# Will this change to a Trainium2 kernel pass its check?

The kernel runs 3 model parts in a row (vitl, musicgen, llama1b) on the 8 cores of one Trainium2 chip. It is written with Tile and Bass and kept as a source tree under src/, which a build step joins into one file. The check builds it, runs it in the instruction-level simulator with the race detector on, and compares the outputs with a reference. The source before the change passes.

## The change

~~~diff
--- a/src/common/exchange.py
+++ b/src/common/exchange.py
@@ -15,7 +15,8 @@
         self._arrives(slot, inc, out)
     def gather(self, slot, part, out, hold=False):
         flat = out[:].rearrange("p r j i -> p r (j i)") if len(out.shape) == 4 else out[:]
-        inc = self.cc.remote_dma_broadcast_einops(flat, part[:], remote_sem=self.cc.sems[slot], repeat="R p f -> S p R f")
+        part = part[:].rearrange("p a f -> p (a f)") if len(part.shape) == 3 else part[:]
+        inc = self.cc.remote_dma_broadcast_einops(flat, part, remote_sem=self.cc.sems[slot], repeat="R p f -> S p R f")
         if hold:
             return lambda: self.cc.wait_inc(self.cc.sems[slot], inc, acquire=[out[:]], block_collective=True)
         self._arrives(slot, inc, out)
--- a/src/common/stream.py
+++ b/src/common/stream.py
@@ -1,26 +1,24 @@
 RING = 24
 RUN = 1024
+DEPTH = 2
 class Stream:
     def __init__(self, core):
         self.core, self.next = core, 0
         self.ring = [core.tc.alloc_semaphore(f"load{i}") for i in range(RING)]
-    def pump(self, loads, name, behind=(), together=False):
+    def pump(self, loads, name):
         nc, tc = self.core.nc, self.core.tc
-        if behind:
-            with self.core.section(f"{name}_behind") as s:
-                nc.sync.keepalive_nop([nc.sync.lower_ap(t[:]) for t in behind])
-                s.sp(nc.sync.nop())
-                s.until(s.sp, *behind)
-        done, groups = {}, [loads] if behind or together else [[load] for load in loads]
+        done, under_way, raised = {}, [], {}
         with tc.tile_critical(name=name, done=done):
-            for group in groups:
-                sem, raised = self.ring[self.next % RING], 0
-                self.next += 1
-                for tensor, source in group:
-                    for dst, src in in_runs(tensor, source):
-                        nc.sync.dma_start(out=dst, in_=src).then_inc(sem, 16)
-                        raised += 16
-                done[(sem, raised)] = [t[:] for t in self.core.tensors_of(*(tensor for tensor, _ in group))]
+            for tensor, source in loads:
+                for dst, src in in_runs(tensor, source):
+                    sem = self.ring[self.next % RING]
+                    self.next += 1
+                    if len(under_way) == DEPTH:
+                        nc.sync.wait_ge(*under_way.pop(0))
+                    nc.sync.dma_start(out=dst, in_=src).then_inc(sem, 16)
+                    raised[sem] = raised.get(sem, 0) + 16
+                    under_way.append((sem, raised[sem]))
+                    done[(sem, raised[sem])] = [t[:] for t in self.core.tensors_of(tensor)]
 def behind_own(w):
     return w.rearrange("(q p e) c -> p q (e c)", q=4, e=2)
 def in_runs(tensor, src):
@@ -29,6 +27,8 @@
         dst = dst.rearrange("p (q e) c -> p q (e c)", e=2)
     if len(dst.shape) == 2:
         return [(dst, src)]
-    cols = dst.shape[2]
-    return [(dst[:, :, at : at + RUN], src[:, :, at : at + RUN]) for at in range(0, cols, RUN)] if cols > RUN else [(dst, src)]
+    rows, cols = dst.shape[1:]
+    step = max(1, 1024 // cols)
+    part = lambda x, j, at: x[:, j : min(j + step, rows), at : min(at + RUN, cols)]
+    return [(part(dst, j, at), part(src, j, at)) for j in range(0, rows, step) for at in range(0, cols, RUN)]
 
--- a/src/llama1b/down.py
+++ b/src/llama1b/down.py
@@ -34,7 +34,7 @@
         for i in range(4):
             ins = nc.tensor.matmul(bank[QUAD * i : QUAD * i + QUAD, COLS], lhsT=k.consts.sel12[:], rhs=p.recv[q][:, quarter(i)], start=False, stop=True)
         nc.scalar.wait_ge(s.pe.sem, s.pe(ins))
-        s.act(nc.scalar.activation(out=p.y[q][:], in_=bank[:, COLS], func=F.Copy))
+        s.act(nc.scalar.activation(out=p.y[:, q, :], in_=bank[:, COLS], func=F.Copy))
         s.until(s.pe, p.recv[q], k.consts.sel12, k.consts.pick, top)
-        s.until(s.act, p.y[q], bank)
+        s.until(s.act, p.y, bank)
 
--- a/src/llama1b/plan.py
+++ b/src/llama1b/plan.py
@@ -12,7 +12,7 @@
         many = lambda n, name, *spec: [hid(f"{name}{i}", *spec) for i in range(n)]
         self.hidT = many(4, "hidT", [128, 2, ROWS])
         self.g, self.u, self.act = (many(2, name, [128, 2, ROWS], F32) for name in ("g", "u", "act"))
-        self.y = many(2, "y", [128, 256])
+        self.y = hid("y", [128, 2, 256])
         self.odd = hid("odd", [128, ROWS])
         self.square, self.root = hid("square", [128, 8, ROWS]), hid("root", [ROWS, 2], F32)
         self.parts, self.scale = hid("parts", [ROWS, 2, ROWS]), hid("scale", [128, ROWS], F32)
@@ -21,7 +21,7 @@
         self.xT = a.place("hT", "l_xT", [128, 8, 8, 12], BF16, at=0)
         w = k.half[0]
         self.send, self.recv = w.send, w.recv
-        self.all = [a.place("all", f"l_all{q}", [128, 8, 256], BF16) for q in (0, 1)]
+        self.all = a.place("all", "l_all", [128, 8, 512], BF16)
         g = self.ins["g_m"]
         self.gains = [("g0", g[0:1024]), ("g1", g[1024:2048])]
     def wide(self, name):
--- a/src/llama1b/rows.py
+++ b/src/llama1b/rows.py
@@ -14,9 +14,9 @@
                                             in1=by_tile, op=A.mult))
             s.ends(s.dve, p.xg[a])
         s.until(s.dve, p.xT, k.first.wide)
-def scale(k, p):
-    nc, bank, r, eye = k.nc, k.banks[7], p.root, k.consts.ident[0:ROWS, 0:ROWS]
-    with k.section("llama_scale") as s:
+def root(k, p):
+    nc, bank, r = k.nc, k.banks[7], p.root
+    with k.section("llama_root") as s:
         nc.tensor.wait_ge(s.act.sem, s.act(nc.scalar.activation(out=p.square[:].rearrange("p j (r u) -> p r j u", r=8), in_=p.xT[:], func=F.Square)))
         for j in range(8):
             ins = nc.tensor.matmul(bank[0:ROWS, 0:1], lhsT=p.square[:, j, :], rhs=k.consts.full[:, 0:1], start=j == 0, stop=j == 7)
@@ -28,7 +28,9 @@
         s.until(s.pe, p.square, k.consts.full)
         s.until(s.dve, bank)
         s.until(s.pool, k.consts.power, r)
-    with k.section("llama_spread") as s:
+def scale(k, p):
+    nc, bank, r, eye = k.nc, k.banks[7], p.root, k.consts.ident[0:ROWS, 0:ROWS]
+    with k.section("llama_scale") as s:
         nc.vector.wait_ge(s.dve.sem, s.dve(nc.vector.tensor_scalar(out=p.parts[:, 0, :], in0=eye, scalar1=r[:, 1:2], scalar2=None, op0=A.mult)))
         n = s.dve(nc.vector.scalar_tensor_tensor(out=p.parts[:, 1, :], in0=eye, scalar=r[:, 1:2], in1=p.parts[:, 0, :], op0=A.mult, op1=A.subtract))
         nc.tensor.wait_ge(s.dve.sem, n)
--- a/src/musicgen/plan.py
+++ b/src/musicgen/plan.py
@@ -22,7 +22,7 @@
         i = self.ins
         t = lambda n: behind_own(i[n][:, :])
         source = lambda n: i[n][:, :].rearrange("(p j) e -> p j e", j=6)
-        first = [(self.mem, i["mem"][:, :]), (self.ck, source("w_ck")), (self.cv, source("w_cv")),
-                 (self.wq, t("w_q")), (self.wk, t("w_k")), (self.wv, t("w_v")), (self.wo, i["w_o"][:, :]), (self.cq, t("w_cq")), (self.co, i["w_co"][:, :])]
-        return first, [(self.up, t("w_up"))], [(self.down, i["w_down"][:, :].rearrange("(m p) e -> p m e", p=128))]
+        return [(self.mem, i["mem"][:, :]), (self.ck, source("w_ck")), (self.cv, source("w_cv")),
+                (self.wq, t("w_q")), (self.wk, t("w_k")), (self.wv, t("w_v")), (self.wo, i["w_o"][:, :]), (self.cq, t("w_cq")), (self.co, i["w_co"][:, :]),
+                (self.up, t("w_up")), (self.down, i["w_down"][:, :].rearrange("(m p) e -> p m e", p=128))]
 
--- a/src/schedule.py
+++ b/src/schedule.py
@@ -25,9 +25,9 @@
 E = mybir.EngineType
 def store(engine, out, rows, n):
     for q in range(4):
-        engine.dma_start(out=out[:, 256 * q : 256 * q + 256].rearrange("(r i) f -> i r f", i=n), in_=rows[32 * q : 32 * q + n, :, :])
+        engine.dma_start(out=out[:, 256 * q : 256 * q + 256].rearrange("(r i) f -> i r f", i=n), in_=rows[32 * q : 32 * q + n])
 def store_half(k, out, h, rows):
-    store(k.nc.sync, out[192 * h : 192 * h + 192, :], rows, 24)
+    store(k.nc.sync, out[192 * h : 192 * h + 192, :], rows[:], 24)
 def run(tc, ins, outs):
     k = Core(tc, ins, outs)
     k.stream = Stream(k)
@@ -35,7 +35,7 @@
     v, m, l = VitlPlan(k), MgPlan(k), LlamaPlan(k)
     k.first, k.gains = Gains(k, "first", [*v.first, *l.gains]), Gains(k, "gains", [*v.gains, *m.gains])
     k.filler = m.wo[:, 0:512]
-    k.x = Exchange(k, [l.xT, *l.all, *(t for w in k.half for t in (*w.recv, w.hT, w.rows, w.rows1))])
+    k.x = Exchange(k, [l.xT, l.all, *(t for w in k.half for t in (*w.recv, w.hT, w.rows, w.rows1))])
     with tc.manual_schedule(engines={E.Activation, E.DVE, E.Pool, E.SP}):
         stages(k, v, m, l, outs)
     k.x.close()
@@ -52,8 +52,10 @@
     v.cols.load(k.nc.scalar)
     vitl_enter.load_biases(k, v)
     consts.build(k)
-    mine, (early, _, _) = v.loads(), m.loads()
-    k.stream.pump(mine[:5], "vitl_load")
+    mine, theirs, last = v.loads(), m.loads(), l.loads()
+    k.stream.pump(mine[:3], "vitl_load")
+    k.gains.load(k.nc.sync)
+    k.stream.pump([*mine[3:], *theirs[:9], *last[:4], *theirs[9:], *last[4:8]], "load")
     consts.preload(k, F.Exp)
     vitl_enter.scales(k, v)
     k.first.spread(7)
@@ -65,14 +67,11 @@
     v.cols.spread(6)
     consts.fill(k, 7, 1, v.wk[:, 0:4, :])
     vitl_enter.heads(k, v, 0)
-    k.stream.pump(k.gains.loads(), "gain_load", behind=[first.hT])
-    k.stream.pump([*mine[5:], *early[:6]], "load0", behind=[second.hT])
     vitl_enter.heads(k, v, 1)
 def vitl(k, v, m, l, merging):
     x, (first, second) = k.x, k.half
     own = [vitl_own.attention(k, v, h) for h in (0, 1)]
     out = [vitl_own.result(k, v, h) for h in (0, 1)]
-    loads, (early, _, _) = l.loads(), m.loads()
     vitl_attn.peaks(k, v, 0)
     consts.fill(k, 8, 4, v.wk[:, 0:4, :])
     vitl_attn.divide(k, v, 0)
@@ -106,7 +105,6 @@
     own[1].open()
     consts.fill(k, 8, 2, v.wo[:, 0:512])
     vitl_mlp.up(k, v, 0, (0, 1, 2))
-    k.stream.pump([*early[6:], *loads[0:2]], "load1", behind=[first.hT])
     own[1].sums()
     vitl_mlp.up(k, v, 0, (3,))
     own[1].scales()
@@ -123,6 +121,7 @@
     mg_prepare.source_flip(k, m)
     mg_prepare.scale(k, m, "wk", "g_a", range(4, 8))
     mg_prepare.source(k, m)
+    k.stream.pump(l.loads()[8:], "down_load")
     mg_prepare.scale(k, m, "wv", "g_a", range(4))
     consts.fill(k, 4, 3, v.wo[:, 0:512])
     out[0].sums()
@@ -143,9 +142,7 @@
     own = [mg_own.attention(k, h, v.y[h]) for h in (0, 1)]
     cross = [mg_own.cross(k, h) for h in (0, 1)]
     result = mg_own.result(k, 0)
-    loads, (_, up, down) = l.loads(), m.loads()
     mg_attn.heads(k, m, 0)
-    k.stream.pump(loads[2:5], "load2", behind=[first.hT])
     mg_attn.peaks(k, m, 0)
     consts.fill(k, 5, 7)
     mg_attn.divide(k, m, 0)
@@ -176,7 +173,6 @@
     mg_attn.peaks(k, m, 1)
     mg_attn.divide(k, m, 1)
     mg_cross.query(k, m, 0)
-    k.stream.pump([*up, *down, *loads[5:6]], "load3", behind=[first.hT])
     k.pool_after(first.hT)
     seen = x.gather(6, v.y[0], first.rows, hold=True)
     mg_attn.turn(k, m, 1)
@@ -212,7 +208,6 @@
     consts.preload(k, F.Gelu_apprx_tanh)
     consts.fill(k, 3, 3)
     mg_mlp.up(k, m, 0)
-    k.stream.pump(loads[6:8], "load4", behind=[first.hT])
     seen()
     mg_mlp.down(k, m, 0)
     x.scatter_half(first)
@@ -230,19 +225,20 @@
     mg_cross.weigh(k, m, 1)
     mg_cross.project(k, m, 1)
     x.scatter_half(second)
+    consts.fill(k, 4, 2)
 def llama1b(k, v, m, l, merging, outs):
     x, (first, second) = k.x, k.half
-    loads, cross, result = l.loads(), mg_own.cross(k, 1), mg_own.result(k, 1)
+    cross, result = mg_own.cross(k, 1), mg_own.result(k, 1)
     llama_rows.gain(k, l)
     llama_gate.gate(k, l, 0)
-    k.stream.pump(loads[8:12], "load5", behind=[l.xT])
+    llama_rows.root(k, l)
+    llama_gate.gate(k, l, 1)
     llama_rows.scale(k, l)
-    llama_gate.gate(k, l, 1)
     consts.preload(k, F.Silu)
     llama_gate.hidden(k, l, 0)
-    cross.open()
     llama_gate.gate(k, l, 2)
     llama_gate.hidden(k, l, 1)
+    cross.open()
     cross.sums()
     llama_gate.gate(k, l, 3)
     llama_gate.hidden(k, l, 2)
@@ -252,14 +248,13 @@
     llama_down.down(k, l, (0, 1))
     cross.leave()
     x.normed(second)
+    cross.low()
     seen = x.gather(7, v.y[1], second.rows, hold=True)
-    cross.low()
-    consts.preload(k, F.Gelu_apprx_tanh)
-    llama_down.down(k, l, (2,))
-    mg_mlp.up(k, m, 1)
-    llama_down.down(k, l, (3,))
+    llama_down.down(k, l, (2, 3))
     for q in (0, 1):
         x.scatter(q, l.send[q], l.recv[q])
+    consts.preload(k, F.Gelu_apprx_tanh)
+    mg_mlp.up(k, m, 1)
     mg_mlp.down(k, m, 1)
     seen()
     x.scatter_half(second)
@@ -267,12 +262,11 @@
     for w in k.half:
         store_half(k, outs[0], w.h, w.rows)
     store_half(k, outs[1], 0, first.rows1)
-    llama_down.own(k, l, 0)
-    x.gather(4, l.y[0], l.all[0])
-    llama_down.own(k, l, 1)
-    x.gather(5, l.y[1], l.all[1])
-    store(k.nc.sync, outs[2][:, 0:1024], l.all[0], 12)
-    store(k.nc.scalar, outs[2][:, 1024:2048], l.all[1], 12)
+    for q in (0, 1):
+        llama_down.own(k, l, q)
+    x.gather(4, l.y, l.all)
+    for q, engine in enumerate((k.nc.sync, k.nc.scalar)):
+        store(engine, outs[2][:, 1024 * q : 1024 * q + 1024], l.all[:, :, 256 * q : 256 * q + 256], 12)
     result.open()
     result.sums()
     x.gather(7, second.top, second.rows1)
~~~

## Review

The diff calls k.gains.load(k.nc.sync) where the old code pumped k.gains.loads(), and it drops pump's behind waits and its together argument. Which lines of src/ define or call Gains, loads, load, pump, together and behind, and does any caller still pass a dropped argument?

~~~text
$ grep -rnE 'Gains|\.loads\(|def loads?\(|\.load\(|pump\(|together|behind=|load_semaphore|\.gains|k\.first\b' src
src/vitl/plan.py:21:        self.gains = [("vitl_g_m", i["g_m"][:]), ("vitl_b_m", i["b_m"][:])]
src/vitl/plan.py:25:    def loads(self):
src/vitl/enter.py:5:def load(k, p):
src/vitl/enter.py:42:    wide = lambda name: k.first[name].unsqueeze(2).broadcast_to([128, 8, OWN])
src/vitl/enter.py:51:        gain = k.first["g_a"].rearrange("p (q e) -> p e q", e=2).unsqueeze(3).broadcast_to([128, 2, 4, OWN])
src/vitl/enter.py:56:        s.until(s.dve, p.xown[h], m.rs, p.scaled[h], k.first.wide, bank, w.yT)
src/musicgen/plan.py:20:        self.gains = [(n, self.ins[n][:]) for n in ("g_a", "b_a", "g_c", "b_c", "g_m", "b_m")]
src/musicgen/plan.py:21:    def loads(self):
src/schedule.py:7:from src.common.vectors import Gains
src/schedule.py:36:    k.first, k.gains = Gains(k, "first", [*v.first, *l.gains]), Gains(k, "gains", [*v.gains, *m.gains])
src/schedule.py:50:    vitl_enter.load(k, v)
src/schedule.py:51:    k.first.load(k.nc.scalar)
src/schedule.py:52:    v.cols.load(k.nc.scalar)
src/schedule.py:55:    mine, (early, _, _) = v.loads(), m.loads()
src/schedule.py:56:    k.stream.pump(mine[:5], "vitl_load")
src/schedule.py:59:    k.first.spread(7)
src/schedule.py:68:    k.stream.pump(k.gains.loads(), "gain_load", behind=[first.hT])
src/schedule.py:69:    k.stream.pump([*mine[5:], *early[:6]], "load0", behind=[second.hT])
src/schedule.py:75:    loads, (early, _, _) = l.loads(), m.loads()
src/schedule.py:85:    k.gains.spread(3)
src/schedule.py:109:    k.stream.pump([*early[6:], *loads[0:2]], "load1", behind=[first.hT])
src/schedule.py:146:    loads, (_, up, down) = l.loads(), m.loads()
src/schedule.py:148:    k.stream.pump(loads[2:5], "load2", behind=[first.hT])
src/schedule.py:179:    k.stream.pump([*up, *down, *loads[5:6]], "load3", behind=[first.hT])
src/schedule.py:215:    k.stream.pump(loads[6:8], "load4", behind=[first.hT])
src/schedule.py:235:    loads, cross, result = l.loads(), mg_own.cross(k, 1), mg_own.result(k, 1)
src/schedule.py:238:    k.stream.pump(loads[8:12], "load5", behind=[l.xT])
src/common/stream.py:7:    def pump(self, loads, name, behind=(), together=False):
src/common/stream.py:14:        done, groups = {}, [loads] if behind or together else [[load] for load in loads]
src/common/vectors.py:3:class Gains:
src/common/vectors.py:11:    def loads(self):
src/common/vectors.py:13:    def load(self, engine):
src/common/vectors.py:14:        for dst, src in self.loads():
src/common/vectors.py:42:    def load(self, engine):
src/common/fold.py:9:                    group(k, s, bank[:, col : col + 1], [(w[:, j, 128 * m : 128 * m + 128], k.gains.bf16(bias)[:, j : j + 1]) for j in range(8)])
src/common/fold.py:12:        s.until(s.pe, bank, k.gains.raw)
src/common/fold.py:30:                s.dve(k.nc.vector.tensor_scalar(out=w[:, j, :], in0=w[:, j, :], scalar1=k.gains[gain][:, j : j + 1], scalar2=None, op0=A.mult))
src/common/fold.py:32:        s.until(s.dve, k.gains.wide)
src/build.py:158:def load(name):
src/llama1b/rows.py:12:            by_tile = k.first[f"g{a}"][:, 4:8].unsqueeze(2).unsqueeze(3).broadcast_to([128, 4, 8, 12])
(45 lines in all)
~~~

The grep showed seven later pumps guarded by behind on hT or xT, all removed, and Gains.load at src/common/vectors.py line 13 issuing loads. Where do the raw gain tiles lie, how is each load waited for, and what reads them in spread?

~~~text
$ cat -n src/common/vectors.py | sed -n '1,60p'
1	from src.common.banks import b16
2	from src.common.ops import BF16, F32
3	class Gains:
4	    def __init__(self, k, name, spec):
5	        self.k, self.name, self.spec = k, name, spec
6	        n = 8 * len(spec)
7	        self.rows = k.arena.place("vitl_entry", f"{name}_rows", [n // 2, 256], BF16)
8	        self.raw = k.arena.place("const", f"{name}_raw", [128, n], BF16)
9	        self.wide = k.arena.place("const", f"{name}_wide", [128, n], F32)
10	        self.at = {name: slice(8 * i, 8 * i + 8) for i, (name, _) in enumerate(spec)}
11	    def loads(self):
12	        return [(self.rows[4 * i : 4 * i + 4, :], src.rearrange("(q f) -> q f", q=4)) for i, (_, src) in enumerate(self.spec)]
13	    def load(self, engine):
14	        for dst, src in self.loads():
15	            engine.dma_start(out=dst, in_=src)
16	    def spread(self, bank):
17	        k, nc = self.k, self.k.nc
18	        rows = self.rows.shape[0]
19	        b = b16(k.banks[bank])
20	        with k.section(self.name) as s:
21	            for e in (0, 1):
22	                ins = nc.tensor.transpose(b[:, rows * e : rows * e + rows], self.rows[:, e::2], k.consts.ident[0:rows, 0:rows])
23	            nc.vector.wait_ge(s.pe.sem, s.pe(ins))
24	            for out in (self.raw, self.wide):
25	                s.dve(nc.vector.tensor_copy(out=out[:].rearrange("p (v e) -> p e v", e=2), in_=b[:, 0 : 2 * rows].rearrange("p (e v) -> p e v", e=2)))
26	            s.until(s.pe, self.rows, k.consts.ident)
27	            s.until(s.dve, self.raw, self.wide, k.banks[bank])
28	    def __getitem__(self, name):
29	        return self.wide[:, self.at[name]]
30	    def bf16(self, name):
31	        return self.raw[:, self.at[name]]
32	class Columns:
33	    def __init__(self, k, layer, spec):
34	        self.k, self.layer, self.spec = k, layer, spec
35	        width = sum(src.shape[1] for _, src in spec)
36	        self.row = k.arena.place("vitl_entry", f"{layer}_row", [1, width], BF16)
37	        self.wide = k.arena.place("const", f"{layer}_columns", [128, width // 128], F32)
38	        self.at, n = {}, 0
39	        for name, src in spec:
40	            self.at[name] = slice(n, n + src.shape[1])
41	            n += src.shape[1]
42	    def load(self, engine):
43	        for name, src in self.spec:
44	            engine.dma_start(out=self.row[:, self.at[name]], in_=src)
45	    def spread(self, bank):
46	        k, nc = self.k, self.k.nc
47	        n = self.wide.shape[1]
48	        with k.section(f"{self.layer}_columns") as s:
49	            for i in range(n):
50	                ins = nc.tensor.matmul(k.banks[bank][:, i : i + 1], lhsT=self.row[:, 128 * i : 128 * i + 128], rhs=k.consts.ones[:, 0:1], start=True, stop=True)
51	            p = s.pe(ins)
52	            nc.vector.wait_ge(s.pe.sem, p)
53	            s.dve(nc.vector.tensor_copy(out=self.wide[:], in_=k.banks[bank][:, 0:n]))
54	            s.until(s.pe, self.row, k.consts.ones)
55	            s.until(s.dve, self.wide, k.banks[bank])
56	    def __getitem__(self, name):
57	        at = self.at[name]
58	        return self.wide[:, at.start // 128 : at.stop // 128]
~~~

Lines 7 and 22 place the gain rows in the arena region vitl_entry and read them by transpose on the tensor engine. Which lines of src/ define the arena regions, and which tensors does each place call put in the same bytes as vitl_entry?

~~~text
$ grep -rnE 'arena|a\.place\(|place\(|vitl_entry|alloc_semaphore|in_order|add_dep' src
src/vitl/plan.py:7:        a, ins = k.arena, k.ins
src/vitl/plan.py:9:        self.wq, self.wk, self.wv = (a.place(f"vitl_{n}", f"vitl_{n}", [128, 8, 128], BF16) for n in ("wq", "wk", "wv"))
src/vitl/plan.py:10:        self.wo = a.place("vitl_wo", "vitl_wo", [128, 1024], BF16)
src/vitl/plan.py:11:        self.up = a.place("vitl_up", "vitl_up", [128, 8, 512], BF16)
src/vitl/plan.py:12:        self.down = a.place("vitl_down", "vitl_down", [128, 4, 1024], BF16)
src/vitl/plan.py:13:        entry = lambda name, shape, dtype=BF16: a.place("vitl_entry", name, shape, dtype)
src/vitl/plan.py:14:        self.y = [a.place("vitl_y", f"vitl_y{h}", [128, 256], BF16) for h in (0, 1)]
src/vitl/plan.py:17:        self.b_o, self.b_down = (a.place("const", f"vitl_{n}", [4, 256], BF16) for n in ("b_o", "b_down"))
src/vitl/plan.py:18:        self.gate = [a.place("flipT", f"vitl_gate{m}", [128, 192], F32, at=768 * m) for m in range(4)]
src/vitl/plan.py:23:        self.bup = a.place("const", "vitl_up_bias", [128, 4], F32)
src/vitl/plan.py:24:        self.bgate = a.place("const", "vitl_gate_bias", [128, 4], F32)
src/musicgen/plan.py:5:        a, ins = k.arena, k.ins
src/musicgen/plan.py:7:        self.wq, self.wk, self.wv, self.cq = (a.place(f"mg_{n}", f"mg_{n}", [128, 8, 128], BF16) for n in ("wq", "wk", "wv", "cq"))
src/musicgen/plan.py:8:        self.ck, self.cv = (a.place(f"mg_{n}", f"mg_{n}", [128, 6, 128], BF16) for n in ("ck", "cv"))
src/musicgen/plan.py:9:        self.wo, self.co = (a.place(f"mg_{n}", f"mg_{n}", [128, 1024], BF16) for n in ("wo", "co"))
src/musicgen/plan.py:10:        self.up = a.place("mg_up", "mg_up", [128, 8, 512], BF16)
src/musicgen/plan.py:11:        self.down = a.place("mg_down", "mg_down", [128, 4, 1024], BF16)
src/musicgen/plan.py:12:        self.mem = a.place("vitl_entry", "mem", [128, 768], BF16)
src/musicgen/plan.py:13:        self.memT = a.place("vitl_entry", "memT", [128, 6, 128], BF16)
src/musicgen/plan.py:14:        self.kT = a.place("heads", "mem_kT", [128, 128], BF16)
src/musicgen/plan.py:15:        self.v = a.place("heads", "mem_v", [128, 128], BF16)
src/musicgen/plan.py:16:        self.bias = a.place("const", "mg_bias", [128, 3], F32)
src/musicgen/plan.py:17:        self.cbias = a.place("const", "mg_cbias", [128, 1], F32)
src/musicgen/plan.py:18:        self.ubias = a.place("const", "mg_ubias", [128, 4], F32)
src/musicgen/plan.py:19:        self.zero = a.place("const", "mg_zero", [128, 1], F32)
src/common/norm.py:4:        self.raw = k.arena.place(region, f"{name}_raw", [128, n, 6], F32)
src/common/norm.py:5:        self.mv = k.arena.place(region, f"{name}_mv", [128, 2 * n], F32)
src/common/norm.py:6:        self.rs = k.arena.place(region, f"{name}_rs", [128, 4 * n], F32)
src/common/norm.py:7:        self.mean = k.arena.place(region, f"{name}_mean", [128, 1], F32)
src/common/arena.py:33:PLAN["vitl_entry"] = PLAN["llama_down"]
src/common/arena.py:42:    def place(self, region, name, shape, dtype, at=None):
src/common/work.py:5:        place, self.h = k.arena.place, h
src/common/work.py:6:        tiles = lambda region, name: [place(region, f"{name}{2 * h + t}", [TILE, 1024], BF16, at=(2 * h + t) * 2048) for t in (0, 1)]
src/common/work.py:8:        self.rows = place("vitl_rows", f"vitl_rows{h}", [128, 8, 256], BF16)
src/common/work.py:9:        self.rows1 = place("mg_rows", f"mg_rows{h}", [128, 8, 256], BF16)
src/common/work.py:10:        self.hT = place("hT", f"hT{h}", [128, 8, 8, OWN], BF16)
src/common/work.py:11:        self.qT = place("heads", f"qT{h}", [128, HALF], BF16)
src/common/work.py:12:        self.kT = place("heads", f"kT{h}", [128, HALF], BF16)
src/common/work.py:13:        self.v = place("heads", f"v{h}", [TILE, 2, 128], BF16)
src/common/work.py:14:        self.mixT = place("heads", f"mixT{h}", [128, HALF], BF16)
(88 lines in all)
~~~

The grep placed mem, memT and the gain rows in vitl_entry, and src/common/arena.py line 33 makes that region the same as llama_down. Which offsets does arena.py give each region, which regions overlap, and does place register anything that orders a later writer?

~~~text
$ cat -n src/common/arena.py | sed -n '1,70p'
1	from src.common.ops import BF16, F32
2	SIZE = {BF16: 2, F32: 4}
3	BASE, END = 16512, 229344
4	KB = 1024
5	WEIGHTS = {
6	    "vitl_wq": 2 * KB, "vitl_wk": 2 * KB, "vitl_wv": 2 * KB, "vitl_wo": 2 * KB,
7	    "vitl_up": 8 * KB, "vitl_down": 8 * KB,
8	    "mg_wq": 2 * KB, "mg_wk": 2 * KB, "mg_wv": 2 * KB, "mg_wo": 2 * KB,
9	    "mg_cq": 2 * KB, "mg_ck": 1536, "mg_cv": 1536, "mg_co": 2 * KB,
10	    "mg_up": 8 * KB, "mg_down": 8 * KB,
11	    "llama_gate": 32 * KB, "llama_up": 32 * KB, "llama_down": 32 * KB,
12	}
13	WORK = {
14	    "all": 2 * 4 * KB,
15	    "hT": 2 * 3 * KB,
16	    "send": 4 * 2 * KB,
17	    "recv": 4 * 2 * KB,
18	    "probs": 4 * 1536,
19	    "flipT": 4 * 1536,
20	    "heads": 3840,
21	    "own": 2 * 2 * KB,
22	    "const": 7 * KB,
23	}
24	def _ends(start, sizes):
25	    out = {}
26	    for name, size in sizes.items():
27	        out[name] = (start, start + size)
28	        start += size
29	    return out, start
30	PLAN, _w = _ends(0, WEIGHTS)
31	_work, _top = _ends(_w, WORK)
32	PLAN |= _work
33	PLAN["vitl_entry"] = PLAN["llama_down"]
34	PLAN["vitl_y"] = PLAN["mg_ck"]
35	PLAN["vitl_rows"] = (PLAN["vitl_wq"][0], PLAN["vitl_wo"][1])
36	PLAN["mg_rows"] = (PLAN["mg_wq"][0], PLAN["mg_wo"][1])
37	PLAN["llama_hid"] = (PLAN["vitl_up"][0], PLAN["vitl_down"][1])
38	assert BASE + _top <= END, BASE + _top - END
39	class Arena:
40	    def __init__(self, nc):
41	        self.nc, self.used = nc, {}
42	    def place(self, region, name, shape, dtype, at=None):
43	        lo, hi = PLAN[region]
44	        size = SIZE[dtype]
45	        for n in shape[1:]:
46	            size *= n
47	        if at is None:
48	            at = self.used.get(region, 0)
49	            self.used[region] = at + (size + 31) // 32 * 32
50	        assert lo + at + size <= hi, (region, name, at, size, hi - lo)
51	        return self.nc.alloc_sbuf_tensor_at(name, list(shape), dtype, offset=BASE + lo + at)
~~~

Line 33 makes vitl_entry the same as llama_down. How does src/common/stream.py today split a load into runs, and how many ring semaphores does each pump take, given that the change restarts its counts in each pump?

~~~text
$ cat -n src/common/stream.py | sed -n '1,40p'
1	RING = 24
2	RUN = 1024
3	class Stream:
4	    def __init__(self, core):
5	        self.core, self.next = core, 0
6	        self.ring = [core.tc.alloc_semaphore(f"load{i}") for i in range(RING)]
7	    def pump(self, loads, name, behind=(), together=False):
8	        nc, tc = self.core.nc, self.core.tc
9	        if behind:
10	            with self.core.section(f"{name}_behind") as s:
11	                nc.sync.keepalive_nop([nc.sync.lower_ap(t[:]) for t in behind])
12	                s.sp(nc.sync.nop())
13	                s.until(s.sp, *behind)
14	        done, groups = {}, [loads] if behind or together else [[load] for load in loads]
15	        with tc.tile_critical(name=name, done=done):
16	            for group in groups:
17	                sem, raised = self.ring[self.next % RING], 0
18	                self.next += 1
19	                for tensor, source in group:
20	                    for dst, src in in_runs(tensor, source):
21	                        nc.sync.dma_start(out=dst, in_=src).then_inc(sem, 16)
22	                        raised += 16
23	                done[(sem, raised)] = [t[:] for t in self.core.tensors_of(*(tensor for tensor, _ in group))]
24	def behind_own(w):
25	    return w.rearrange("(q p e) c -> p q (e c)", q=4, e=2)
26	def in_runs(tensor, src):
27	    dst = tensor[:]
28	    if len(dst.shape) == 3 and dst.shape[1] == 2 * src.shape[1]:
29	        dst = dst.rearrange("p (q e) c -> p q (e c)", e=2)
30	    if len(dst.shape) == 2:
31	        return [(dst, src)]
32	    cols = dst.shape[2]
33	    return [(dst[:, :, at : at + RUN], src[:, :, at : at + RUN]) for at in range(0, cols, RUN)] if cols > RUN else [(dst, src)]
~~~

Line 33 of src/common/arena.py makes vitl_entry and llama_down one region, and the diff's new ring can reuse a semaphore with counts restarted at zero. Which lines of lib/ handle the done argument of tile_critical and clear or offset its semaphores?

~~~text
$ grep -rnE 'tile_critical|\bdone\b|sem_clear|clear_sem|reset_sem|keepalive_nop' lib/concourse
(library or docs, not printed)
~~~

Lines 15 to 23 of stream.py gave old pumps one ring semaphore per group and line 33 split only columns; the library grep pointed to tile_critical at lines 849 to 854 of lib/concourse/tile_rust.pyi. Does its text say who clears a done semaphore, and whether a value lower than the final count may be named?

~~~text
$ cat -n lib/concourse/tile_rust.pyi | sed -n '847,925p'
(library or docs, not printed)
~~~

Lines 849 to 855 of tile_rust.pyi hold a bare signature with no text on clearing. Which lines of docs/ state how done= names a semaphore and value, who clears that semaphore, and what reuse in a later critical body requires?

~~~text
$ grep -rnE 'done=|done\b.*(semaphore|tile_critical)|tile_critical.*(clear|wait|zero|done|reus)|(clear|zero|reus).*tile_critical|then_inc.*(critical|wait)' docs
(library or docs, not printed)
~~~

The docs grep pointed to docs/trainium-docs/programming-models/02-tile.md lines 118 to 160: values in done= count from a section's entry and sections may share a semaphore. Which of those rules decide the new pump, where a ring semaphore recurs inside one body, each run from the third on waits for the one two runs back, and the last two are left to done=?

~~~text
$ cat -n docs/trainium-docs/programming-models/02-tile.md | sed -n '118,176p'
(library or docs, not printed)
~~~

Line 157 of 02-tile.md adds the count at entry of a semaphore listed in done= to the body's own wait_ge; within a body the wait two runs back is the kernel's own. By line 154, where done= is used, two tensors count as aliases if alloc_sbuf_tensor_at gave them common bytes and their names differ (a self-built SBTensorHandle is no alias); except among the accesses within one body, Tile then keeps their accesses in order as it does overlapping ones of a single tensor. A tile of vitl_entry written before down_load and read after it would likely be lost. Which lines place tiles there or use xown, scaled, mem, memT, rows and row, and where is consts.fill defined?

~~~text
$ grep -rnE 'entry\(|vitl_entry"|\.(xown|scaled|memT|mem|pos|tmp|row)\b|Columns\(|Norm\(|Stats\(|def fill|cols\.spread|region=|banks\[4\]' src
src/vitl/plan.py:13:        entry = lambda name, shape, dtype=BF16: a.place("vitl_entry", name, shape, dtype)
src/vitl/plan.py:15:        self.xown = [entry(f"xown{h}", [96, 256]) for h in (0, 1)]
src/vitl/plan.py:16:        self.scaled = [entry(f"xscaled{h}", [128, 192], F32) for h in (0, 1)]
src/vitl/plan.py:22:        self.cols = Columns(k, "vitl", [(n, i[b][:].unsqueeze(0)) for n, b in (("bq", "b_q"), ("bk", "b_k"), ("bv", "b_v"), ("bup", "b_up"))])
src/vitl/enter.py:10:        nc.sync.dma_start(out=p.xown[h][:], in_=rows.rearrange("i (q f) -> (i q) f", q=4))
src/vitl/enter.py:20:            n = s.dve(dve.bn_stats(out=m.raw[0:ROWS, h, :], in_=p.xown[h][:]))
src/vitl/enter.py:37:        s.until(s.dve, *p.xown, m.raw, m.mv, bank)
src/vitl/enter.py:44:        n = s.dve(dve.tensor_scalar(out=w.yn[0:ROWS, :], in0=p.xown[h][:], scalar1=m.rs[0:ROWS, 2 * h : 2 * h + 1], scalar2=m.rs[0:ROWS, 6 + h : 7 + h],
src/vitl/enter.py:52:        n = s.dve(dve.tensor_tensor(out=by_pair(p.scaled[h][:]), in0=bank[:, 0 : 2 * ROWS].rearrange("p (e q i) -> p e q i", q=4, e=2), in1=gain, op=A.mult))
src/vitl/enter.py:54:        s.dve(dve.tensor_tensor(out=w.yT[:].rearrange("p (j i) -> p j i", j=8), in0=p.scaled[h][:].rearrange("p (j i) -> p j i", j=8), in1=wide("b_a"), op=A.add))
src/vitl/enter.py:56:        s.until(s.dve, p.xown[h], m.rs, p.scaled[h], k.first.wide, bank, w.yT)
src/vitl/own.py:5:    return Own(k, f"vitl_own{h}", k.half[h], [(k.consts.perm[:], p.xown[h][:]), bias(k, p.b_o)], k.half[h].top)
src/musicgen/plan.py:12:        self.mem = a.place("vitl_entry", "mem", [128, 768], BF16)
src/musicgen/plan.py:13:        self.memT = a.place("vitl_entry", "memT", [128, 6, 128], BF16)
src/musicgen/plan.py:25:        first = [(self.mem, i["mem"][:, :]), (self.ck, source("w_ck")), (self.cv, source("w_cv")),
src/musicgen/prepare.py:9:            ins = nc.tensor.transpose(b[:, 128 * j : 128 * j + 128], p.mem[:, j::6], k.consts.ident[:])
src/musicgen/prepare.py:11:        s.act(nc.scalar.activation(out=p.memT[:].rearrange("p j t -> p (j t)"), in_=b[:, 0:768], func=F.Copy))
src/musicgen/prepare.py:12:        s.until(s.pe, p.mem, k.consts.ident)
src/musicgen/prepare.py:13:        s.until(s.act, p.memT, bank)
src/musicgen/prepare.py:17:        group(k, s, bank[:, 0:128], [(p.ck[:, j, :], p.memT[:, j, :]) for j in range(6)])
src/musicgen/prepare.py:18:        n = group(k, s, bank[:, 128:256], [(p.memT[:, j, :], p.cv[:, j, :]) for j in range(6)])
src/musicgen/prepare.py:23:        s.until(s.pe, p.memT, p.ck, p.cv)
src/schedule.py:65:    v.cols.spread(6)
src/common/arena.py:33:PLAN["vitl_entry"] = PLAN["llama_down"]
src/common/consts.py:85:def fill(k, n, bank, rows=None):
src/common/vectors.py:7:        self.rows = k.arena.place("vitl_entry", f"{name}_rows", [n // 2, 256], BF16)
src/common/vectors.py:36:        self.row = k.arena.place("vitl_entry", f"{layer}_row", [1, width], BF16)
src/common/vectors.py:44:            engine.dma_start(out=self.row[:, self.at[name]], in_=src)
src/common/vectors.py:50:                ins = nc.tensor.matmul(k.banks[bank][:, i : i + 1], lhsT=self.row[:, 128 * i : 128 * i + 128], rhs=k.consts.ones[:, 0:1], start=True, stop=True)
src/common/vectors.py:54:            s.until(s.pe, self.row, k.consts.ones)
~~~

xown reaches Own through src/vitl/own.py line 5, so own[1]'s last read against down_load decides that alias. consts.fill takes n then bank, so fill(k, 4, 2) writes bank 2. Where does Own read its terms, which own[1] steps follow schedule.py line 125, and which code holds banks 2 and 7?

~~~text
$ grep -rnE 'banks\[|own\[1\]|class Own|def (open|sums|low|leave)\b|Own\(|in self\.(\w+):' src
src/vitl/enter.py:15:    nc, m, c, bank, dve = k.nc, p.moments, k.consts, k.banks[0], k.nc.vector
src/vitl/enter.py:39:def leave(k, p, h):
src/vitl/enter.py:40:    nc, w, m, c, bank, dve = k.nc, k.half[h], p.moments, k.consts, k.banks[2 + h], k.nc.vector
src/vitl/own.py:5:    return Own(k, f"vitl_own{h}", k.half[h], [(k.consts.perm[:], p.xown[h][:]), bias(k, p.b_o)], k.half[h].top)
src/vitl/own.py:7:    return Own(k, f"vitl_out{h}", k.half[h], [*both(k, k.half[h]), bias(k, p.b_down)], p.y[h])
src/musicgen/own.py:3:    return Own(k, f"mg_own{h}", k.half[h], [(k.consts.ident[:], rows[:])], k.half[h].top)
src/musicgen/own.py:5:    return Own(k, f"mg_own_cross{h}", k.half[h], both(k, k.half[h]), k.half[h].top)
src/musicgen/own.py:7:    return Own(k, f"mg_out{h}", k.half[h], both(k, k.half[h]), k.half[h].top, norm=False)
src/musicgen/prepare.py:5:    nc, bank = k.nc, k.banks[2]
src/musicgen/prepare.py:15:    nc, bank = k.nc, k.banks[2]
src/schedule.py:106:    own[1].open()
src/schedule.py:110:    own[1].sums()
src/schedule.py:112:    own[1].scales()
src/schedule.py:113:    own[1].normalize()
src/schedule.py:119:    own[1].leave()
src/schedule.py:121:    own[1].low()
src/schedule.py:194:    own[1].open()
src/schedule.py:203:    own[1].sums()
src/schedule.py:205:    own[1].scales()
src/schedule.py:206:    own[1].normalize()
src/schedule.py:207:    own[1].leave()
src/schedule.py:210:    own[1].low()
src/common/owner.py:5:class Own:
src/common/owner.py:11:    def open(self):
src/common/owner.py:20:    def sums(self):
src/common/owner.py:65:    def leave(self):
src/common/owner.py:67:    def low(self):
src/common/consts.py:89:            ins = k.nc.tensor.matmul(k.banks[bank][:], lhsT=k.consts.ident[:], rhs=rows, start=True, stop=True)
src/common/consts.py:91:        s.until(s.pe, k.consts.ident, k.banks[bank], *k.tensors_of(rows))
src/common/vectors.py:19:        b = b16(k.banks[bank])
src/common/vectors.py:27:            s.until(s.dve, self.raw, self.wide, k.banks[bank])
src/common/vectors.py:43:        for name, src in self.spec:
src/common/vectors.py:50:                ins = nc.tensor.matmul(k.banks[bank][:, i : i + 1], lhsT=self.row[:, 128 * i : 128 * i + 128], rhs=k.consts.ones[:, 0:1], start=True, stop=True)
src/common/vectors.py:53:            s.dve(nc.vector.tensor_copy(out=self.wide[:], in_=k.banks[bank][:, 0:n]))
src/common/vectors.py:55:            s.until(s.dve, self.wide, k.banks[bank])
src/common/fold.py:3:    bank = k.banks[bank]
src/common/fold.py:14:    nc, bank, col = k.nc, k.banks[bank], 0
src/build.py:71:        if name in self.own:
src/build.py:73:        if name not in self.names:
src/build.py:110:        if isinstance(n, (ast.FunctionDef, ast.AsyncFunctionDef, ast.ClassDef)) and not local(n.name) and n.name in self.own:
(53 lines in all)
~~~

own[1].low() is at line 121, before down_load; fill writes bank 2 with start=True, and those lines did not show all the code that holds banks 2 and 7 or where Own reads its terms. In src/common/exchange.py, do slots, arrival waits and readiness hold with the llama scatters moved up and two final gathers merged on slot 4?

~~~text
$ cat -n src/common/exchange.py | sed -n '1,60p'
1	GROUP = [list(range(8))]
2	SLOTS = 8
3	class Exchange:
4	    def __init__(self, core, outs):
5	        self.core = core
6	        self.guard = core.tc.collective(replica_groups=GROUP, sems=SLOTS, shared_outs=[o[:] for o in outs])
7	        self.cc = self.guard.__enter__()
8	    def close(self):
9	        self.guard.__exit__(None, None, None)
10	    def _arrives(self, slot, inc, out):
11	        self.cc.wait_inc(self.cc.sems[slot], inc, acquire=[out[:]])
12	    def scatter(self, slot, part, out, rows=12):
13	        inc = self.cc.remote_dma_broadcast_einops(
14	            out[:], part[:], remote_sem=self.cc.sems[slot], rearrange="R (S i) f -> S (R i) f", sizes={"i": rows})
15	        self._arrives(slot, inc, out)
16	    def gather(self, slot, part, out, hold=False):
17	        flat = out[:].rearrange("p r j i -> p r (j i)") if len(out.shape) == 4 else out[:]
18	        inc = self.cc.remote_dma_broadcast_einops(flat, part[:], remote_sem=self.cc.sems[slot], repeat="R p f -> S p R f")
19	        if hold:
20	            return lambda: self.cc.wait_inc(self.cc.sems[slot], inc, acquire=[out[:]], block_collective=True)
21	        self._arrives(slot, inc, out)
22	    def scatter_half(self, w, tiles=(0, 1)):
23	        for t in tiles:
24	            self.scatter(2 * w.h + t, w.send[t], w.recv[t])
25	    def normed(self, w):
26	        self.gather(4 + w.h, w.yT, w.hT)
~~~

exchange.py lines 22 to 26 put scatter_half on slots 0 to 3 and normed on 4 and 5; the llama scatters take slots 0 and 1 in schedule.py. Each non-held exchange calls wait_inc on its slot with its output in acquire= (lines 10 to 21), and so does the merged gather on slot 4. Line 1 spans all cores. Readiness inside the library and the holders of banks 2 and 7 remain open. Does the changed kernel pass?

## Verdict

1. The change issues weight loads early in two-deep runs, drops the behind waits, moves llama_down loads, merges two gathers and reorders llama1b.
2. Ring reuse: a semaphore can recur within one body and across pumps. The new code waits two runs back within a body. For a semaphore listed in done=, 02-tile.md lines 147 and 157 count values from the section's entry and hold an increment back while the section before it has not yet reached its count; by line 174 increments from other cores are not held back. Premature waits look closed.
3. Memory: arena.py line 33 shares vitl_entry with llama_down. down_load follows own[1].low() at schedule.py line 121, gains.spread at line 85, and source, which reads memT (prepare.py lines 17 to 23). For sections with done=, and except among the accesses within one body, 02-tile.md line 154 has Tile keep accesses to aliases (given common bytes by alloc_sbuf_tensor_at, with differing names) in order as it does overlapping ones of a single tensor. Closed for the tenants shown.
4. Gains: load issues ordinary DMAs (vectors.py lines 13 to 15). By 02-tile.md line 153, Tile holds an instruction in the body of a section with done= behind what was done before to its tensors, so spread likely waits for them.
5. Runs: the new slices step both rows and columns and clip at the edges, so they cover each tile.
6. Gather: [128, 2, 256] flattens to 512 columns, matching l_all; 8 x 512 x 2 = 8192 bytes fits the all region. A gather that is not held calls wait_inc on its slot with its output in acquire= (exchange.py lines 10 to 21).
7. Still open: bank 2 at fill(k, 4, 2), bank 7 around root and scale, Own's term reads, and library readiness for the moved scatters. Sections name their banks, so failure is unlikely. The weightiest risk, item 3, comes out safe.

Forecast: passes.

## The check

~~~text
tile_stack_vitl_musicgen_llama1b.py: 37 modules, 1415 lines
Relative error of output 0 in the simulator: 3.860e-03
Relative error of output 1 in the simulator: 5.912e-03
Relative error of output 2 in the simulator: 6.884e-03
1 passed
~~~

## What the pass rests on

The check passed with one test and relative errors of at most 6.884e-03, which agrees with the answer. Trace item 3 weighed most: down_load shares bytes with memT. In src/schedule.py as changed, which calls stand between source_flip and the down_load pump, and how are those lines written?

~~~text
$ cat -n src/schedule.py | sed -n '76,136p'
76	    consts.fill(k, 8, 4, v.wk[:, 0:4, :])
77	    vitl_attn.divide(k, v, 0)
78	    vitl_attn.turn(k, v, 0)
79	    vitl_attn.weigh(k, v, 0)
80	    vitl_attn.project(k, v, 0)
81	    x.scatter_half(first)
82	    vitl_attn.peaks(k, v, 1)
83	    own[0].open()
84	    k.gains.spread(3)
85	    fold.products(k, "vitl_fold", [vitl_mlp.products(v)], 3)
86	    consts.fill(k, 4, 2, v.wo[:, 0:512])
87	    vitl_attn.divide(k, v, 1)
88	    vitl_attn.turn(k, v, 1, (0,))
89	    own[0].sums()
90	    vitl_attn.turn(k, v, 1, (1,))
91	    own[0].scales()
92	    fold.biases(k, "vitl_fold_out", [vitl_mlp.products(v)], 3)
93	    vitl_mlp.prepare(k, v)
94	    vitl_attn.weigh(k, v, 1)
95	    own[0].normalize()
96	    own[0].leave()
97	    x.normed(first)
98	    vitl_attn.project(k, v, 1)
99	    x.scatter_half(second)
100	    own[0].low()
101	    vitl_mlp.scale(k, v)
102	    consts.preload(k, F.Sigmoid)
103	    fold.products(k, "mg_fold", mg_prepare.products(m, "attn"), 3)
104	    fold.biases(k, "mg_fold_out", mg_prepare.products(m, "attn"), 3)
105	    own[1].open()
106	    consts.fill(k, 8, 2, v.wo[:, 0:512])
107	    vitl_mlp.up(k, v, 0, (0, 1, 2))
108	    own[1].sums()
109	    vitl_mlp.up(k, v, 0, (3,))
110	    own[1].scales()
111	    own[1].normalize()
112	    mg_prepare.scale(k, m, "wq", "g_a")
113	    vitl_mlp.down(k, v, 0, (0,))
114	    mg_prepare.scale(k, m, "wk", "g_a", range(4))
115	    vitl_mlp.down(k, v, 0, (1,))
116	    x.scatter_half(first)
117	    own[1].leave()
118	    x.normed(second)
119	    own[1].low()
120	    out[0].open()
121	    mg_prepare.source_flip(k, m)
122	    mg_prepare.scale(k, m, "wk", "g_a", range(4, 8))
123	    mg_prepare.source(k, m)
124	    k.stream.pump(l.loads()[8:], "down_load")
125	    mg_prepare.scale(k, m, "wv", "g_a", range(4))
126	    consts.fill(k, 4, 3, v.wo[:, 0:512])
127	    out[0].sums()
128	    consts.fill(k, 2, 3, v.wo[:, 0:512])
129	    out[0].scales()
130	    consts.fill(k, 2, 3, v.wo[:, 0:512])
131	    out[0].normalize()
132	    out[0].leave()
133	    x.normed(first)
134	    vitl_mlp.up(k, v, 1)
135	    vitl_mlp.down(k, v, 1)
136	    x.scatter_half(second)
~~~

Line 121 is source_flip, line 122 a scale, line 123 source, and the down_load pump follows at line 124. What does the check report when the pump precedes source, so that memT, written by the flip, is still to be read by prepare.py lines 17 and 18?

The place of down_load behind mg_prepare.source in src/schedule.py guards memT, which lies in vitl_entry and so in the bytes of llama_down. By 02-tile.md line 154, for sections with done=, accesses to tensors that alloc_sbuf_tensor_at gave common bytes and differing names are kept in order as overlapping ones of a single tensor are, except among the accesses within one body, so the loads should wait for the flip's write and source for the loads. With the pump ahead of source, the matmuls in src/musicgen/prepare.py lines 17 and 18 should read llama_down's weights as memT. That is a bad read, likely reported as potentially conflicting, and not a data race, since the waits would still order both sides.

~~~diff
--- a/src/schedule.py
+++ b/src/schedule.py
@@ -120,8 +120,8 @@
     out[0].open()
     mg_prepare.source_flip(k, m)
     mg_prepare.scale(k, m, "wk", "g_a", range(4, 8))
+    k.stream.pump(l.loads()[8:], "down_load")
     mg_prepare.source(k, m)
-    k.stream.pump(l.loads()[8:], "down_load")
     mg_prepare.scale(k, m, "wv", "g_a", range(4))
     consts.fill(k, 4, 3, v.wo[:, 0:512])
     out[0].sums()
~~~

Bad read: the build accepts the order, then the simulator stops on a tensor-engine read of memT in src/musicgen/prepare.py line 17 or 18, potentially conflicting with a llama_down tensor. No data race is named.

~~~text
tile_stack_vitl_musicgen_llama1b.py: 37 modules, 1415 lines
E   concourse.bass_interp.WorkerFailure: Worker process crashed during simulation: 1 (exit code 1), 2 (exit code 1), 3 (exit code 1), 4 (exit code 1), 5 (exit code 1), 6 (exit code 1), 7 (exit code 1), 8 (exit code 1)
E   Worker 1 raised RuntimeError: Attempt to read data for sbuf tensor timed_kernel/memT_195 (id: 107) accessed memory that's potentially conflicting with
E     - timed_kernel/llama_down0_210 (debug: Some(OpDebugInfo(OpDebugInfoData { op_name: None, tensorizer_id: None, filename: Some("tile_stack_vitl_musicgen_llama1b.py"), lineno: Some(77), bass_funcname: Some("common_arena__Arena.place"), kernel_name: Some("test_tile_stack_vitl_musicgen_llama1b:timed_kernel"), 
E    [len(self.mem_ids) = 170]
E   caused by RuntimeError: in instruction I-1390: OpDebugInfo(OpDebugInfoData { op_name: None, tensorizer_id: None, filename: Some("tile_stack_vitl_musicgen_llama1b.py"), lineno: Some(24), bass_funcname: Some("common_ops__group"), kernel_name: Some("test_tile_stack_vitl_musicgen_llama1b:timed_kernel"), 
E   (The other workers' errors are in this exception's `raised`, and on stderr.)
1 failed
~~~

## Why

In src/common/arena.py, line 33 gives vitl_entry the bytes of llama_down, and src/musicgen/plan.py places memT in vitl_entry. The changed src/schedule.py pumps down_load at line 124, after mg_prepare.source at line 123, whose matmuls read memT (src/musicgen/prepare.py lines 17 and 18); that version passed. With only these two calls swapped, all eight workers crashed, and worker 1 reported a read of memT potentially conflicting with llama_down0, in an instruction traced to common_ops__group. The runs do not isolate the alias ordering of 02-tile.md line 154, the reused ring semaphores, the two-deep waits, the merged gather on slot 4 or the reordered llama1b calls. In these runs, loading llama_down after mg_prepare.source held, as in the source before the change, and loading it between source_flip and source failed.

Read before the verdict: src/common/vectors.py:1-60, src/common/arena.py:1-70, src/common/stream.py:1-40, lib/concourse/tile_rust.pyi:847-925, docs/trainium-docs/programming-models/02-tile.md:118-176, src/common/exchange.py:1-60.
